# Will this change to a Trainium2 kernel pass its check?

The kernel runs 3 model parts in a row (pythia1b, helium, granmoe) on the 8 cores of one Trainium2 chip. It is written with Tile and Bass and kept as a source tree under src/, which a build step joins into one file. The check builds it, runs it in the instruction-level simulator with the race detector on, and compares the outputs with a reference. The source before the change passes.

## The change

~~~diff
--- a/src/schedule.py
+++ b/src/schedule.py
@@ -68,15 +68,17 @@
         up.tiles(k, s, LATE, (6, 7))
         s.frees(k.mark["scores"], p.q, p.k)
     with Section(k) as s:
-        k.stream.run(s, granmoe_load.cache(k, "v"))
         tables.residual(k, s)
         rotation.spread(k, s)
     rotation.emit(k)
     with Section(k) as s:
         down.tiles(k, s, LATE, EVEN)
     k.x.scatter_parts(p.recv[LATE][0][:], p.part[LATE][0][:])
+    values = granmoe_load.cache(k, "v")
     with Section(k) as s:
-        down.tiles(k, s, LATE, ODD)
+        wait(k.nc.sync, down.tiles(k, s, LATE, ODD[:4]))
+        k.stream.run(s, values[:2])
+        down.tiles(k, s, LATE, ODD[4:])
     k.x.scatter_parts(p.recv[LATE][1][:], p.part[LATE][1][:])
 def late_exchange(k):
     p = k.py
@@ -84,7 +86,10 @@
         up.tiles(k, s, EARLY, (0,))
         wait(k.nc.vector, k.mark["hid", EARLY, 0])
         fold.tile_on_dve(k, s, LATE, 0)
-        up.tiles(k, s, EARLY, (1, 2, 3))
+        up.tiles(k, s, EARLY, (1, 2))
+        wait(k.nc.sync, (k.pe, k.pe.n))
+        k.stream.run(s, granmoe_load.cache(k, "v")[2:])
+        up.tiles(k, s, EARLY, (3,))
         fold.tile_on_dve(k, s, LATE, 1)
         up.tiles(k, s, EARLY, (4,))
     for j in range(2):
@@ -93,9 +98,10 @@
     nc, p = k.nc, k.py
     with Section(k) as s:
         last = [(f, *up.product(k, s, EARLY, f)) for f in (5, 6, 7)]
-        for one in last:
+        for one in last[:2]:
             up.finish(k, s, EARLY, *one)
         gains = helium_norm.gains(k, s, 0)
+        up.finish(k, s, EARLY, *last[2])
         odd_weights(k, s, gains[0], last[-1][-1])
         gains += helium_norm.gains(k, s, 1)
         nc.scalar.preload_act_table(ACT.Sqrt)
@@ -109,7 +115,9 @@
         gate.finish(k, s, made, roots[0])
     rows.send(k, p.late_rows, p.rows[LATE])
     with Section(k) as s:
-        down.tiles(k, s, EARLY, EVEN[:4])
+        down.tiles(k, s, EARLY, EVEN)
+    k.x.scatter_parts(p.recv[EARLY][0][:], p.part[EARLY][0][:])
+    with Section(k) as s:
         helium_down.tiles(k, s, range(8))
     k.x.scatter_parts(k.he.recv[0][:], k.he.part[0][:])
     with Section(k) as s:
@@ -127,24 +135,21 @@
 def granmoe(k):
     p, he = k.py, k.he
     with Section(k) as s:
-        down.tiles(k, s, EARLY, EVEN[4:5])
+        down.tiles(k, s, EARLY, ODD[:1])
         helium_fold.tile(k, s, 0)
     k.x.send(k.gr.y1[:], he.own[0][:, LAST], repeat="R p t -> S p R t")
     k.x.scatter_parts(he.recv[1][:], he.part[1][:])
     with Section(k) as s:
         k.nc.scalar.preload_act_table(ACT.Sqrt)
-        down.tiles(k, s, EARLY, EVEN[5:])
-        down.tiles(k, s, EARLY, ODD[:2])
+        down.tiles(k, s, EARLY, ODD[1:5])
         h, squared = granmoe_norm.rows(k, s)
         root = granmoe_norm.root(k, s, squared)
         there = granmoe_project.emit(k, s, h, root)
-    k.x.scatter_parts(p.recv[EARLY][0][:], p.part[EARLY][0][:])
     with Section(k) as s:
-        down.tiles(k, s, EARLY, ODD[2:3])
+        down.tiles(k, s, EARLY, ODD[5:6])
         new, _ = granmoe_project.turn(k, s, there)
-        down.tiles(k, s, EARLY, ODD[3:4])
+        down.tiles(k, s, EARLY, ODD[6:])
         folded = helium_fold.tile_on_dve(k, s, 1)
-        down.tiles(k, s, EARLY, ODD[4:])
         helium_fold.arrived(k, s)
     k.x.scatter_parts(p.recv[EARLY][1][:], p.part[EARLY][1][:])
     with Section(k) as s:
~~~

## Review

The change moves the loads of the cache "v" and the down tiles in src/schedule.py. How do late_exchange, helium and granmoe read before the change?

~~~text
$ cat -n src/schedule.py | sed -n '81,160p'
81	def late_exchange(k):
82	    p = k.py
83	    with Section(k) as s:
84	        up.tiles(k, s, EARLY, (0,))
85	        wait(k.nc.vector, k.mark["hid", EARLY, 0])
86	        fold.tile_on_dve(k, s, LATE, 0)
87	        up.tiles(k, s, EARLY, (1, 2, 3))
88	        fold.tile_on_dve(k, s, LATE, 1)
89	        up.tiles(k, s, EARLY, (4,))
90	    for j in range(2):
91	        k.x.gather_tiles(p.y[j][:], p.own[LATE][j][:])
92	def helium(k):
93	    nc, p = k.nc, k.py
94	    with Section(k) as s:
95	        last = [(f, *up.product(k, s, EARLY, f)) for f in (5, 6, 7)]
96	        for one in last:
97	            up.finish(k, s, EARLY, *one)
98	        gains = helium_norm.gains(k, s, 0)
99	        odd_weights(k, s, gains[0], last[-1][-1])
100	        gains += helium_norm.gains(k, s, 1)
101	        nc.scalar.preload_act_table(ACT.Sqrt)
102	        wait(nc.scalar, last[-1][-1])
103	        total = helium_norm.squares(k, s)
104	        roots = []
105	        made = gate.products(k, s, gains, {
106	            6: lambda _: rows.turn(k, s, p.own[LATE], (0, 1), p.rows[LATE], p.rows[LATE][:, :, 0]),
107	            10: lambda _: roots.append(helium_norm.root(k, s, total)),
108	        })
109	        gate.finish(k, s, made, roots[0])
110	    rows.send(k, p.late_rows, p.rows[LATE])
111	    with Section(k) as s:
112	        down.tiles(k, s, EARLY, EVEN[:4])
113	        helium_down.tiles(k, s, range(8))
114	    k.x.scatter_parts(k.he.recv[0][:], k.he.part[0][:])
115	    with Section(k) as s:
116	        helium_down.tiles(k, s, range(8, 16))
117	        output.zeros(k, s)
118	def odd_weights(k, s, here, up_done):
119	    wait(k.nc.sync, here)
120	    marks = k.stream.run(s, helium_load.gate_up(k, 1))
121	    for half in range(2):
122	        k.mark["weights", 8 + 4 * half] = marks[2 * half:2 * half + 2]
123	    k.stream.run(s, helium_load.down(k) + granmoe_load.output(k))
124	    wait(k.nc.gpsimd, up_done)
125	    wait(k.nc.sync, keys.pad(k, s))
126	    k.stream.run(s, granmoe_load.cache(k, "k") + granmoe_load.projections(k))
127	def granmoe(k):
128	    p, he = k.py, k.he
129	    with Section(k) as s:
130	        down.tiles(k, s, EARLY, EVEN[4:5])
131	        helium_fold.tile(k, s, 0)
132	    k.x.send(k.gr.y1[:], he.own[0][:, LAST], repeat="R p t -> S p R t")
133	    k.x.scatter_parts(he.recv[1][:], he.part[1][:])
134	    with Section(k) as s:
135	        k.nc.scalar.preload_act_table(ACT.Sqrt)
136	        down.tiles(k, s, EARLY, EVEN[5:])
137	        down.tiles(k, s, EARLY, ODD[:2])
138	        h, squared = granmoe_norm.rows(k, s)
139	        root = granmoe_norm.root(k, s, squared)
140	        there = granmoe_project.emit(k, s, h, root)
141	    k.x.scatter_parts(p.recv[EARLY][0][:], p.part[EARLY][0][:])
142	    with Section(k) as s:
143	        down.tiles(k, s, EARLY, ODD[2:3])
144	        new, _ = granmoe_project.turn(k, s, there)
145	        down.tiles(k, s, EARLY, ODD[3:4])
146	        folded = helium_fold.tile_on_dve(k, s, 1)
147	        down.tiles(k, s, EARLY, ODD[4:])
148	        helium_fold.arrived(k, s)
149	    k.x.scatter_parts(p.recv[EARLY][1][:], p.part[EARLY][1][:])
150	    with Section(k) as s:
151	        rows.turn(k, s, he.own, (0, 1), he.rows, he.rows[:, :, :, 0], folded)
152	        folded = fold.tile(k, s, EARLY, 0)
153	    rows.send_tiles(k, he.rows)
154	    with Section(k) as s:
155	        turned = keys.pairs(k, s, range(12))
156	        wait(k.nc.sync, turned[5])
157	        rows.turn(k, s, p.own[EARLY], (0,), p.rows[EARLY][0], p.rows[EARLY][0][:, :, 0], folded)
158	        there = granmoe_scores.emit(k, s, turned)
159	        folded = fold.tile(k, s, EARLY, 1)
160	        there = granmoe_mix.turn(k, s, there)
~~~

The file list of the tree is still unknown. Which files stand in src/?

~~~text
$ wc -l src/*
    1 src/NAME
  206 src/build.py
   38 src/common/arena.py
   22 src/common/banks.py
   13 src/common/constants.py
   29 src/common/evacuate.py
   39 src/common/exchange.py
    8 src/common/fold.py
   22 src/common/kernel.py
    8 src/common/matmul.py
    9 src/common/names.py
   57 src/common/order.py
   15 src/common/rms.py
   25 src/common/rows.py
   31 src/common/setup.py
   20 src/common/softmax.py
   23 src/common/stream.py
    7 src/common/transpose.py
   36 src/common/vectors.py
    9 src/common/warm.py
    7 src/granmoe/config.py
   23 src/granmoe/keys.py
   18 src/granmoe/load.py
   35 src/granmoe/mix.py
   19 src/granmoe/norm.py
   33 src/granmoe/output.py
   30 src/granmoe/plan.py
   45 src/granmoe/project.py
   25 src/granmoe/rotation.py
   17 src/granmoe/scores.py
    5 src/helium/config.py
   20 src/helium/down.py
   22 src/helium/fold.py
   54 src/helium/gate.py
   10 src/helium/load.py
   33 src/helium/norm.py
   22 src/helium/plan.py
   15 src/main.py
   12 src/pythia1b/config.py
   20 src/pythia1b/down.py
   24 src/pythia1b/fold.py
   31 src/pythia1b/load.py
   31 src/pythia1b/mix.py
   76 src/pythia1b/norm.py
   53 src/pythia1b/plan.py
   90 src/pythia1b/project.py
   17 src/pythia1b/rotary.py
   29 src/pythia1b/scores.py
   30 src/pythia1b/tables.py
   30 src/pythia1b/up.py
  179 src/schedule.py
 1673 total
~~~

The change touches the stream, Section, wait, down, up, gains and the exchange order; 51 files are listed by name. How do Section, wait and mark handle semaphores in src/common/order.py?

~~~text
$ cat -n src/common/order.py | sed -n '1,57p'
1	class Count:
2	    def __init__(self, tc, name):
3	        self.name, self.sem = name, tc.alloc_semaphore(name)
4	        self.n = 0
5	        self.entry = 0
6	        self.seen = {}
7	    def up(self, inst, after=None, by=1):
8	        if after is not None and after[1] > after[0].entry:
9	            inst.wait_op(after[0].sem, after[1] - after[0].entry, "sem-ge")
10	        inst.then_inc(self.sem, by)
11	        self.n += by
12	        return self, self.n
13	def flat(marks):
14	    for mark in marks:
15	        if isinstance(mark, list):
16	            yield from flat(mark)
17	        elif mark is not None:
18	            yield mark
19	def wait(engine, *marks):
20	    for mark in flat(marks):
21	        count, value = mark
22	        if value > count.entry and value > count.seen.get(engine, 0):
23	            engine.wait_ge(count.sem, value - count.entry)
24	            count.seen[engine] = value
25	class Section:
26	    def __init__(self, k):
27	        self.k, self.done, self.last, self.constants = k, {}, {}, {}
28	    def __enter__(self):
29	        for count in self.k.counts:
30	            count.entry = count.n
31	            count.seen = {}
32	        self.guard = self.k.tc.tile_critical(done=self.done)
33	        self.guard.__enter__()
34	        self.banks = {}
35	        self.k.section = self
36	        return self
37	    def frees(self, mark, *tensors):
38	        count, value = mark
39	        assert value > count.entry, "a mark from before this section"
40	        for t in tensors:
41	            before = self.last.get((t.name, count.name))
42	            self.last[t.name, count.name] = (count, max(value, before[1] if before else 0), t)
43	    def __exit__(self, *exc):
44	        if exc[0] is None:
45	            for bank in self.banks.values():
46	                for mark in flat([bank.free]):
47	                    if mark[1] > mark[0].entry:
48	                        self.frees(mark, bank.tensor)
49	            for count, value, t in self.last.values():
50	                self.done.setdefault((count.sem, value - count.entry), []).append(t[:])
51	            for count in self.k.counts:
52	                if count.n > count.entry:
53	                    self.done.setdefault((count.sem, count.n - count.entry), [])
54	            if self.done:
55	                self.done[next(iter(self.done))].extend(t[:] for t in self.constants.values())
56	            self.k.section = None
57	        return self.guard.__exit__(*exc)
~~~

Marks older than the section's entry cause no wait in src/common/order.py (lines 8 and 22), and frees goes into the section's done map. How does the stream in src/common/stream.py queue its loads and count them?

~~~text
$ cat -n src/common/stream.py | sed -n '1,23p'
1	from src.common.order import Count, wait
2	LANES = 8
3	class Stream:
4	    def __init__(self, k):
5	        self.nc = k.nc
6	        self.lanes = [Count(k.tc, f"lane{i}") for i in range(LANES)]
7	        self.last = [None] * LANES
8	        self.turn = 0
9	    def load(self, s, tensor, dst, src, queue=None):
10	        i = self.turn % LANES
11	        self.turn += 1
12	        queue = queue or self.nc.sync
13	        wait(queue, self.last[i])
14	        self.last[i] = self.lanes[i].up(queue.dma_start(out=dst, in_=src), by=16)
15	        s.frees(self.last[i], tensor)
16	        return self.last[i]
17	    def batch(self, s, count, loads, queue):
18	        for _, dst, src in loads:
19	            mark = count.up(queue.dma_start(out=dst, in_=src), by=16)
20	        s.frees(mark, *(tensor for tensor, _, _ in loads))
21	        return mark
22	    def run(self, s, loads):
23	        return [self.load(s, tensor, dst, src) for tensor, dst, src in loads]
~~~

Stream.load (lines 9 to 16) calls wait on the last mark of its lane ahead of the dma_start; a mark from before the section gives no wait. Where does src/granmoe/plan.py place v, and over which offsets?

~~~text
$ cat -n src/granmoe/plan.py | sed -n '1,30p'
1	from src.common.names import BF, F32, P
2	from src.granmoe.config import K, KEYS, PAIRS, ROWS
3	class Plan:
4	    def __init__(self, k):
5	        a = k.arena.place
6	        self.w_q = a("tail", 0, "g_w_q", [P, K, P], BF, (0, 10))
7	        self.w_kv = a("tail", 2048, "g_w_kv", [P, K, P], BF, (0, 10))
8	        self.rot = a("tail", 4096, "g_rot", [P, 3, P], BF, (0, 10))
9	        self.sel = a("small", 384, "g_sel", [P, 2, P], BF, (0, 6))
10	        self.swp = a("small", 896, "g_swp", [P, 2, P], BF, (0, 6))
11	        self.angles = a("tail", 4864, "g_angles", [P, 64], BF, (5, 6))
12	        self.angle_row = a("tail", 4992, "g_angle_row", [1, 64], BF, (0, 6))
13	        self.w_o = a("mlp", 36864, "g_w_o", [P, 1024], BF, (8, 10))
14	        self.keys = [a("hm", 3072 * j, f"g_keys{j}", [P, 24, 64], BF, (8, 9)) for j in range(3)]
15	        self.v = [a("att", 5376 + 3072 * j, f"g_v{j}", [P, 24, 64], BF, (5, 10)) for j in range(3)]
16	        self.kt = a("early", 0, "g_kt", [P, PAIRS, KEYS], BF, (9, 10))
17	        self.y1 = a("small", 0, "g_y1", [P, K, ROWS], BF, (0, 11))
18	        self.sq = a("early", 14720, "g_sq", [P, K, ROWS], BF, (10, 10))
19	        self.h = a("early", 15104, "g_h", [P, K, ROWS], BF, (10, 10))
20	        self.root = a("early", 15488, "g_root", [P, ROWS], F32, (10, 10))
21	        self.qkv = a("early", 15584, "g_qkv", [P, 2, ROWS], BF, (10, 10))
22	        self.qb = a("early", 15680, "g_qb", [P, PAIRS * 52], BF, (10, 10))
23	        self.vn = a("early", 16928, "g_vn", [ROWS, 64], BF, (10, 10))
24	        self.p = a("early", 17056, "g_p", [48, KEYS], BF, (10, 10))
25	        self.pt = a("early", 17728, "g_pt", [P, 3, 48], BF, (10, 10))
26	        self.mix = a("early", 18016, "g_mix", [P, ROWS], BF, (10, 10))
27	        self.y2 = a("early", 18112, "g_y2", [P, K, ROWS], BF, (11, 11))
28	        self.rows = a("early", 18496, "g_rows", [ROWS, 1024], BF, (11, 11))
29	        self.soft = a("early", 20544, "g_soft", [48, 4], F32, (10, 10))
30	        self.recv = a("small", 3072, "g_recv", [P, 8, 192], BF, (0, 11))
~~~

The v tensors lie at att 5376 plus 3072 per index (line 15), with phases 5 to 10. Which pythia tensors share att, hid, part or early, by src/pythia1b/plan.py?

~~~text
$ cat -n src/pythia1b/plan.py | sed -n '1,53p'
1	from src.common.names import BF, F32, P
2	from src.pythia1b.config import FF_TILES, HALF, K, Q, ROWS
3	class Plan:
4	    def __init__(self, k):
5	        a = k.arena.place
6	        self.w_k = a("early", 0, "w_k", [P, K, 256], BF, (0, 2))
7	        self.w_q = a("early", 8192, "w_q", [P, K, 256], BF, (0, 2))
8	        self.w_v = a("early", 16384, "w_v", [P, K, 256], BF, (0, 2))
9	        self.x = [a("early", 24576 + 4096 * i, f"x{i}", [P, 2048], BF, (0, 1)) for i in range(3)]
10	        self.xt = a("early", 36864, "xt", [P, K, ROWS], BF, (1, 2))
11	        self.ha = a("early", 49152, "ha", [P, K, ROWS + 2], BF, (1, 2))
12	        self.hm = a("hm", 0, "hm", [P, K, ROWS + 2], BF, (1, 6))
13	        self.w_o = a("mlp", 0, "w_o", [P, 2, 2048], BF, (0, 10))
14	        self.w_up = [a("mlp", 8192 * (1 + i), f"w_up{i}", [P, 4, 1024], BF, (0, 6)) for i in range(4)]
15	        self.w_down = [a("mlp", 8192 * (5 + i), f"w_down{i}", [P, 2, 2048], BF, (0, 10)) for i in range(4)]
16	        self.stats = a("att", 14208, "stats", [P, 2, 4, 6], F32, (1, 2))
17	        self.sums = a("att", 14400, "sums", [P, 2], F32, (1, 2))
18	        self.junk = a("att", 5376, "junk", [P, 2048], BF, (1, 1))
19	        self.mv = a("att", 14496, "mv", [P, 2, 3], F32, (1, 2))
20	        self.var = a("att", 14528, "var", [P, 2, 2], F32, (1, 2))
21	        self.split = a("att", 14560, "split", [P, 2, 2, 3], BF, (1, 2))
22	        self.mean = a("part", 6144, "mean_bc", [P, ROWS], F32, (2, 8))
23	        self.root = a("part", 7680, "root_bc", [P, ROWS], F32, (2, 8))
24	        self.tmp = [a("part", 9216 + 1536 * i, f"tmp{i}", [P, ROWS], F32, (2, 2)) for i in range(2)]
25	        self.pre = [a("part", 9216 + 768 * i, f"pre{i}", [P, HALF], F32, (3, 8)) for i in range(4)]
26	        self.folded = a("const", 1632, "folded", [P, 14, 2], F32, (2, 6))
27	        self.up_bias = a("const", 1760, "up_bias", [P, FF_TILES, 2], F32, (2, 6))
28	        self.soft = a("const", 1536, "soft", [Q, 4, 4], F32, (3, 4))
29	        self.bias = a("const", 1600, "bias_od", [P, 2], F32, (0, 11))
30	        self.xc = a("att", 2304, "xc", [P, 3, 256], BF, (1, 6))
31	        self.angle_rows = a("att", 1536, "angle_rows", [Q, 2, P], BF, (0, 1))
32	        self.angles = a("part", 2048, "angles", [Q, 4, 4, 32], BF, (0, 2))
33	        self.xct = a("att", 0, "xct", [P, 2, ROWS], BF, (0, 11))
34	        self.cos = a("att", 3840, "cos", [64, ROWS], BF, (0, 2))
35	        self.sin = a("att", 4608, "sin", [64, ROWS], BF, (0, 2))
36	        self.k = a("att", 5376, "k", [P, 2, ROWS], BF, (2, 4))
37	        self.q = a("att", 6912, "q", [P, 2, ROWS], BF, (2, 4))
38	        self.v = a("att", 8448, "v", [P, 3, 256], BF, (2, 4))
39	        self.vt = a("part", 0, "vt", [P, 2, ROWS], BF, (2, 4))
40	        self.turn = a("att", 9984, "turn", [64, 2, ROWS], F32, (2, 2))
41	        self.p = [a("att", 9984 + 768 * i, f"p{i}", [Q, ROWS], BF, (3, 4)) for i in range(4)]
42	        self.pt = [a("att", 3840, "pt_early", [P, 2, HALF], BF, (4, 4)), a("att", 13056, "pt_late", [P, 3, HALF], BF, (4, 4))]
43	        self.mix = [a("att", 1536, "mix_early", [P, 2, HALF], BF, (4, 10)), a("att", 4608, "mix_late", [P, 2, HALF], BF, (4, 5))]
44	        self.hid = [[a("hid", 3072 * (1 - h) + 384 * f, f"hid{h}{f}", [P, HALF], BF, (4, 5) if h else (6, 10)) for f in range(FF_TILES)] for h in range(2)]
45	        self.part = [[a("part", 3072 * j, f"part{h}{j}", [P, 8, HALF], BF, (5, 6) if h else (9, 11)) for j in range(2)] for h in range(2)]
46	        self.recv = [None, [a("late", 3072 * j, f"recv1{j}", [P, 8, HALF], BF, (0, 6)) for j in range(2)]]
47	        self.recv[0] = [a(*at, f"recv0{j}", [P, 8, HALF], BF, life) for j, (at, life) in enumerate(((("att", 2304), (7, 11)), (("mlp", 24576), (10, 11))))]
48	        self.y = [a("late", 6144 + 3072 * j, f"y{j}", [P, 8, HALF], BF, (0, 10)) for j in range(2)]
49	        self.own = [[a("small", 6144 + 768 * (1 - h) + 384 * j, f"own{h}{j}", [P, HALF], BF, (5, 11)) for j in range(2)] for h in range(2)]
50	        self.seen = a("const", 1824, "seen", [1, 16], BF, (0, 1))
51	        self.acc = [a("early", 29824, "acc0", [P, 4, HALF], F32, (10, 10)), a("early", 56320, "acc1", [P, 4, HALF], F32, (6, 6))]
52	        self.rows = [[a("mlp", 16384 + 4096 * j, f"rows0{j}", [Q, 2, 8, P], BF, (10, 11)) for j in range(2)], a("small", 8448, "rows1", [Q, 2, 1, 256], BF, (6, 11))]
53	        self.late_rows = k.nc.dram_tensor("late_rows", [Q, 2, 8, 256], BF)
~~~

recv0 of EARLY lies at att 2304, next to v. Which helium tensors lie in part, att, mlp or early, by src/helium/plan.py?

~~~text
$ cat -n src/helium/plan.py | sed -n '1,22p'
1	from src.common.names import BF, F32, P
2	from src.helium.config import FF, ROWS, UNITS
3	class Plan:
4	    def __init__(self, k):
5	        a = k.arena.place
6	        self.w_gate = [a("early", 28160 * j, f"w_gate{j}", [P, 8, UNITS], BF, (3, 8)) for j in range(2)]
7	        self.w_up = [a("early", 28160 * j + 14080, f"h_w_up{j}", [P, 8, UNITS], BF, (3, 8)) for j in range(2)]
8	        self.w_down = [a("mlp", 8192 * (1 + i), f"h_w_down{i}", [P, 2, 2048], BF, (8, 9)) for i in range(3)]
9	        self.w_down.append(a("mlp", 32768, "h_w_down3", [P, 1, 2048], BF, (8, 9)))
10	        self.g = [a("early", 56320 + 768 * i, f"g{i}", [P, ROWS], F32, (8, 8)) for i in range(2)]
11	        self.u = [a("early", 57856 + 768 * i, f"u{i}", [P, ROWS], F32, (8, 8)) for i in range(2)]
12	        self.root = a("early", 59392, "root", [P, ROWS], F32, (8, 8))
13	        self.sq = [a("hm", 9216 + 1536 * i, f"sq{i}", [P, 4, ROWS], BF, (8, 8)) for i in range(2)]
14	        self.acc = [a("small", at, f"h_acc{i}", [P, 2, ROWS], F32, (8, 8)) for i, at in enumerate((9472, 1408))]
15	        self.sums = a("small", 11008, "h_sums", [P, ROWS], BF, (8, 8))
16	        self.seen = a("small", 9472, "h_seen", [1, 16], BF, (10, 10))
17	        self.h = [a("part", 3072 * j, f"h{j}", [P, 8, ROWS], BF, (8, 8)) for j in range(2)]
18	        self.hid = [a("hid", 384 * f, f"h_hid{f}", [P, ROWS], BF, (8, 9)) for f in range(len(FF))]
19	        self.part = [a("part", 6144 + 3072 * j, f"h_part{j}", [P, 8, ROWS], BF, (9, 10)) for j in range(2)]
20	        self.recv = [a("late", 3072 * j, f"h_recv{j}", [P, 8, ROWS], BF, (9, 11)) for j in range(2)]
21	        self.own = [a("small", 7680 + 384 * j, f"h_own{j}", [P, ROWS], BF, (10, 11)) for j in range(2)]
22	        self.rows = a("mlp", 8192, "h_rows", [96, 2, 2, 8, P], BF, (10, 11))
~~~

Offsets so far: v0 to v2 span att 5376 to 14592 and recv00 spans att 2304 to 5376, so they meet at 5376. What does src/pythia1b/up.py do in product, finish and tiles, on which engines and with which marks, frees and banks?

~~~text
$ cat -n src/pythia1b/up.py | sed -n '1,30p'
1	from src.common import matmul
2	from src.common.names import ACT, ALU, P
3	from src.common.order import wait
4	from src.pythia1b import norm
5	from src.pythia1b.config import HALF, K, LATE, columns
6	def product(k, s, half, f):
7	    p = k.py
8	    bank = k.banks.next(s)
9	    first = columns(half).start
10	    n = HALF + 2 if half == LATE else HALF
11	    pairs = [(p.w_up[c // 4][:, c % 4, f * P:(f + 1) * P], p.hm[:, c, first:first + n]) for c in range(K)]
12	    done = matmul.group(k, bank, bank.f[:, 0:n], pairs)
13	    s.frees(done, p.hm, *p.w_up)
14	    return bank, done
15	def finish(k, s, half, f, bank, done):
16	    nc, p = k.nc, k.py
17	    pre, kept, m = p.pre[f % 4], p.folded[:, 6 + f, :], None
18	    if half == LATE:
19	        wait(nc.vector, done)
20	        m = k.dve.up(nc.vector.tensor_tensor(out=kept, in0=bank.f[:, HALF:HALF + 2], in1=p.up_bias[:, f, :], op=ALU.add))
21	        s.frees(m, p.up_bias)
22	    m = norm.centre(k, bank, done, HALF, columns(half), pre, kept[:, 0:1], m, k.mark.get(("pre", f % 4)))
23	    wait(nc.scalar, m)
24	    there = k.act.up(nc.scalar.activation(out=p.hid[half][f][:], in_=pre[:], func=ACT.Gelu_apprx_tanh, bias=kept[:, 1:2], scale=1.0))
25	    k.mark["hid", half, f] = k.mark["pre", f % 4] = there
26	    s.frees(there, p.hid[half][f], pre, p.folded)
27	    s.frees(m, p.mean, p.root, p.folded)
28	def tiles(k, s, half, which):
29	    for f in which:
30	        finish(k, s, half, f, *product(k, s, half, f))
~~~

What does src/helium/norm.py do in gains, squares and root, and on which engines?

~~~text
$ cat -n src/helium/norm.py | sed -n '1,33p'
1	from src.common import rms, setup
2	from src.common.names import ACT, ALU
3	from src.common.order import wait
4	from src.helium.config import EPS, K, ROWS
5	def gains(k, s, j):
6	    nc, p = k.nc, k.he
7	    marks = [k.dve.up(nc.vector.tensor_scalar_mul(p.h[j][:, r, :], k.py.y[j][:, r, :], k.col("helium_g_m", 2 * r + j))) for r in range(8)]
8	    s.frees(marks[-1], k.py.y[j])
9	    return marks
10	def squares(k, s):
11	    nc, p = k.nc, k.he
12	    read, total = [None, None], None
13	    for c in range(4):
14	        j, r = divmod(4 * c, 8)
15	        sq, acc = p.sq[c % 2], p.acc[min(c, 1)]
16	        wait(nc.scalar, read[c % 2])
17	        there = k.act.up(nc.scalar.activation(out=sq[:], in_=k.py.y[j][:, r:r + 4, :], func=ACT.Square))
18	        s.frees(there, k.py.y[j])
19	        wait(nc.vector, there, total)
20	        read[c % 2] = total = k.dve.up(nc.vector.tensor_tensor(out=acc[:], in0=sq[:, 0:2, :], in1=sq[:, 2:4, :], op=ALU.add))
21	        if c:
22	            total = k.dve.up(nc.vector.tensor_tensor(out=p.acc[0][:], in0=p.acc[0][:], in1=acc[:], op=ALU.add), after=total)
23	    total = k.dve.up(nc.vector.tensor_tensor(out=p.sums[:], in0=p.acc[0][:, 0, :], in1=p.acc[0][:, 1, :], op=ALU.add), after=total)
24	    s.frees(total, *p.sq, *p.acc)
25	    return total
26	def root(k, s, total):
27	    p = k.he
28	    bank = k.banks.next(s)
29	    done = rms.add_squares(k, bank.f[:, 0:ROWS], [p.sums[:]], True, True, bank.free, total)
30	    s.frees(done, p.sums)
31	    there = rms.inverse_root(k, bank, done, bank.f[:, 0:ROWS], p.root[:], 128 * K, setup.eps_column(k, EPS), ACT.Silu)
32	    s.frees(there, p.root)
33	    return there
~~~

gains runs on nc.vector (line 7 of src/helium/norm.py) and odd_weights makes nc.sync wait for gains[0] ahead of loads over mlp 8192 to 36864, where w_up still lies. Hazards: that wait no longer follows finish of tile 7; part and att overlaps; lane counts; exchange order. On which engine, behind which wait, does norm.centre run?

~~~text
$ grep -rnE 'def centre|def |wait\(|nc\.(vector|scalar|gpsimd|sync|tensor)' src/pythia1b/norm.py
5:def statistics(k, i):
8:        m = k.dve.up(nc.vector.bn_stats(out=p.stats[:, i, c, :], in_=p.x[i][:, 512 * c:512 * c + 512]))
9:    return k.dve.up(nc.vector.bn_aggr(out=p.var[:, i, :], in_=p.stats[:, i]), after=m)
10:def statistics_on_act(k, s):
12:    act = nc.scalar
18:def turn(k, s, i, h, reader):
27:def emit(k, s):
29:    act, dve = nc.scalar, nc.vector
44:def root(k, s, first, last):
47:    wait(nc.scalar, first)
48:    k.act.up(nc.scalar.activation(out=p.mv[:, 0, 0:2], in_=p.var[:, :, 1], func=ACT.Sqrt, bias=eps, scale=1.0))
49:    rooted = k.act.up(nc.scalar.activation(out=p.mv[:, 0, 2:3], in_=p.sums[:, 1:2], func=ACT.Sqrt, bias=eps, scale=1.0 / 2048), after=last)
50:    nc.scalar.preload_act_table(ACT.Exp)
51:    k.dve.up(nc.vector.tensor_scalar_mul(p.mv[:, 1, 0:2], p.var[:, :, 0], -1.0), after=first)
52:    m = k.dve.up(nc.vector.reciprocal(out=p.mv[:, 0, :], in_=p.mv[:, 0, :]), after=rooted)
53:    m = k.dve.up(nc.vector.tensor_copy(out=p.split[:, :, 0, :], in_=p.mv[:]), after=m)
54:    m = k.dve.up(nc.vector.tensor_tensor(out=p.split[:, :, 1, :], in0=p.mv[:], in1=p.split[:, :, 0, :], op=ALU.subtract), after=m)
57:def spread(k, s, m):
60:    for v, out, engine in ((1, p.mean, nc.scalar), (0, p.root, nc.scalar)):
62:        wait(nc.tensor, bank.free, m)
66:                inst = nc.tensor.matmul(bank.f[:, P * i:P * (i + 1)], lhsT=column, rhs=k.use(k.ident)[:], start=part == 0, stop=part == 1)
72:def centre(k, bank, done, n, rows, tmp, weight, *marks):
74:    wait(nc.vector, done, *marks)
75:    bank.free = m = k.dve.up(nc.vector.scalar_tensor_tensor(out=tmp[:, 0:n], in0=p.mean[:, rows], scalar=weight, in1=bank.f[:, 0:n], op0=ALU.mult, op1=ALU.add))
76:    return k.dve.up(nc.vector.tensor_tensor(out=tmp[:, 0:n], in0=tmp[:, 0:n], in1=p.root[:, rows], op=ALU.mult), after=m)
~~~

What does src/helium/load.py return for gate_up and down, how many loads, and into which tensors?

~~~text
$ cat -n src/helium/load.py | sed -n '1,10p'
1	from src.common.names import P
2	def tiles(ap):
3	    return ap.rearrange("(k p) n -> p k n", p=P)
4	def gate_up(k, j):
5	    both = ((k.he.w_gate[j], "helium_w_gate"), (k.he.w_up[j], "helium_w_up"))
6	    return [(t, t[:, r:r + 4, :], k.ins[name][:, :].rearrange("(r j p) n -> j p r n", j=2, p=P)[j, :, r:r + 4, :]) for r in (0, 4) for t, name in both]
7	def down(k):
8	    p, w = k.he, k.ins["helium_w_down"]
9	    loads = [(p.w_down[i], p.w_down[i][:], tiles(w[256 * i:256 * i + 256, :])) for i in range(3)]
10	    return loads + [(p.w_down[3], p.w_down[3][0:112, 0, :], w[768:880, :])]
~~~

centre waits on nc.vector for the up product (line 74 of src/pythia1b/norm.py), so DVE passed product 7 ahead of gains[0] before; h_w_down 0 to 3 come from helium_load.down and overlap w_up. Does matmul.group in src/common/matmul.py count its mark on nc.tensor and wait only for the bank?

~~~text
$ cat -n src/common/matmul.py | sed -n '1,8p'
1	from src.common.order import wait
2	def group(k, bank, out, pairs, *marks):
3	    nc = k.nc
4	    wait(nc.tensor, bank.free, *marks)
5	    last = len(pairs) - 1
6	    for i, (left, right) in enumerate(pairs):
7	        inst = nc.tensor.matmul(out, lhsT=left, rhs=right, start=i == 0, stop=i == last)
8	    return k.pe.up(inst)
~~~

group counts only its last matmul on k.pe (line 8 of src/common/matmul.py). The open question now is whether the check reports the unordered loads over w_up.

## Verdict

1. The change splits the v loads, scatters EARLY part 0 earlier, and puts gains(0) ahead of up.finish of tile 7.
2. Before, centre (src/pythia1b/norm.py line 74) made nc.vector wait for product 7, and gains[0] (src/helium/norm.py line 7) followed on nc.vector. Through src/schedule.py line 119, nc.sync thus started behind product 7.
3. Now gains[0] follows finish of tiles 5 and 6 alone, so that wait proves products 5 and 6. Line 123 then loads h_w_down at mlp 8192 to 36864. w_up spans 8192 to 40960 (src/pythia1b/plan.py line 14), and product 7 reads all four w_up tensors.
4. Nothing read restores the order: line 124 holds gpsimd, line 125 comes after the loads, and lane waits know DMAs only.
5. v0 to v2 span att 5376 to 14592; recv00 ends at 5376; the earlier tenants of the v bytes end by phase 4 and those of the recv00 bytes by phase 6. Lane turns keep their order.
6. The earlier scatter follows gains on both y tensors; its remote ordering was not read through and stays open, likely harmless.
7. The heaviest risk is step 3: h_w_down is written while product 7 may read w_up, a data race.

Forecast: data race.

## The check

~~~text
tile_stack_pythia1b_helium_granmoe.py: 49 modules, 1522 lines
E   concourse.bass_interp.WorkerRaceCondition: Worker process crashed during simulation: 1 (exit code 1), 2 (exit code 1), 3 (exit code 1), 4 (exit code 1), 5 (exit code 1), 6 (exit code 1), 7 (exit code 1), 8 (exit code 1)
E   Worker 1 raised bass_rust.RaceCondition: Single-core race (core 0)
E   WRITE(timed_kernel/h_w_down0_198) without proper synchronization with prior op READ(timed_kernel/w_up0_113) which is PE instruction #655, but this WRITE is only synchronized with PE instructions through #654. The current op is SDMA packets on HWDGE queue of SP (qSPDynamicHW) engines 0,1,2,3,4,5,6,7,8,9,10,11,12,13,14,15 (#44 on engine 0).
E   Prior Instruction I-1589 :  PE Matmult wait:S[act]>=48 out=[dt.float32@bank3_set:[[512, 128], [1, 192]]] in=[dt.bfloat16@timed_kernel/hm_111_set:[[6176, 128], [1, 192]], dt.bfloat16@timed_kernel/w_up0_113_set+896:[[4096, 128], [1, 128]]] start_tensor_calc=True stop_tensor_calc=False tile_size=(128, 128) tile_position=(0, 0)  layer=timed_kernel
E   Current Instruction I-1633 :  SP DMACopy wait:S[pe]>=64 out=[dt.bfloat16@timed_kernel/h_w_down0_198_set:[[4096, 128], [2048, 2], [1, 2048]]] in=[dt.bfloat16@helium_w_down_set:[[2048, 128], [262144, 2], [1, 2048]]] queue=qSPDynamicHW mode=Copy oob_is_err=True cce_op=AluOpType.bypass single_packet=False ant_dge_precooked=True  update:S[lane0]+=16 layer=timed_kernel
E   Prior READ AP: PhysicalAccessPattern(ap=[[4096, 128], [1, 128]], offset=896, dtype=dt.bfloat16, dynamic_ap_info=None, memref='timed_kernel/w_up0_113', memsetref='timed_kernel/w_up0_113_set', shape_register=None, bass_ap=None)
E   Current WRITE AP: PhysicalAccessPattern(ap=[[4096, 128], [2048, 2], [1, 2048]], offset=0, dtype=dt.bfloat16, dynamic_ap_info=None, memref='timed_kernel/h_w_down0_198', memsetref='timed_kernel/h_w_down0_198_set', shape_register=None, bass_ap=None)
E   Shadow view of prior READ:771
E   Shadow view of current WRITE:1210
E   Prior Instruction Traceback:
E     File "test_sim_stack_pythia1b_helium_granmoe.py", line 1161, in test_tile_stack_pythia1b_helium_granmoe
E       _rtest()
E     File "test_sim_stack_pythia1b_helium_granmoe.py", line 867, in test_tile_stack_pythia1b_helium_granmoe
E       _ret = tile_stack_pythia1b_helium_granmoe_kernel(tc, ins, outs)
E     File "src/main.py:15, in tile_stack_pythia1b_helium_granmoe_kernel
E       schedule__run(tc, ins, outs)
E     File "src/schedule.py:28, in schedule__run
E       schedule__helium(k)
E     File "src/schedule.py:100, in schedule__helium
E       last = [(f, *pythia1b_up__product(k, s, pythia1b_config__EARLY, f)) for f in (5, 6, 7)]
E     File "src/pythia1b/up.py:12, in pythia1b_up__product
E       done = common_matmul__group(k, bank, bank.f[:, 0:n], pairs)
E     File "src/common/matmul.py:7, in common_matmul__group
E       inst = nc.tensor.matmul(out, lhsT=left, rhs=right, start=i == 0, stop=i == last)
E   Current Instruction Traceback:
E     File "test_sim_stack_pythia1b_helium_granmoe.py", line 1161, in test_tile_stack_pythia1b_helium_granmoe
E       _rtest()
E     File "test_sim_stack_pythia1b_helium_granmoe.py", line 867, in test_tile_stack_pythia1b_helium_granmoe
E       _ret = tile_stack_pythia1b_helium_granmoe_kernel(tc, ins, outs)
E     File "src/main.py:15, in tile_stack_pythia1b_helium_granmoe_kernel
E       schedule__run(tc, ins, outs)
E     File "src/schedule.py:28, in schedule__run
E       schedule__helium(k)
E     File "src/schedule.py:105, in schedule__helium
E       schedule__odd_weights(k, s, gains[0], last[-1][-1])
E     File "src/schedule.py:131, in schedule__odd_weights
E       k.stream.run(s, helium_load__down(k) + granmoe_load__output(k))
E     File "src/common/stream.py:23, in run
E       return [self.load(s, tensor, dst, src) for tensor, dst, src in loads]
E     File "src/common/stream.py:14, in load
E       self.last[i] = self.lanes[i].up(queue.dma_start(out=dst, in_=src), by=16)
E   caused by RuntimeError: in instruction I-1633: OpDebugInfo(OpDebugInfoData { op_name: None, tensorizer_id: None, filename: Some("tile_stack_pythia1b_helium_granmoe.py"), lineno: Some(187), bass_funcname: Some("common_stream__Stream.load"), kernel_name: Some("test_tile_stack_pythia1b_helium_granmoe:timed_kernel"), 
E   (The other workers' errors are in this exception's `raised`, and on stderr.)
1 failed
~~~

## Finding the cause

The run answered that the check reports the loads: RaceCondition names h_w_down0 against w_up0, PE matmul 655 against 654. The earlier scatter into recv00 stays open. Which lines read or write xc, mix and cos, tenants of att 2304 to 5376?

~~~text
$ grep -rnE 'p\.xc\b|\.mix\[|p\.cos\b|p\.sin\b|\.pt\[|recv\[' src
src/schedule.py:20:    targets = [*k.py.recv[LATE], *k.py.recv[EARLY], *k.py.y, k.gr.y1, *k.he.recv, k.gr.recv, k.he.rows, *k.py.rows[EARLY]]
src/schedule.py:76:    k.x.scatter_parts(p.recv[LATE][0][:], p.part[LATE][0][:])
src/schedule.py:82:    k.x.scatter_parts(p.recv[LATE][1][:], p.part[LATE][1][:])
src/schedule.py:119:    k.x.scatter_parts(p.recv[EARLY][0][:], p.part[EARLY][0][:])
src/schedule.py:122:    k.x.scatter_parts(k.he.recv[0][:], k.he.part[0][:])
src/schedule.py:141:    k.x.scatter_parts(he.recv[1][:], he.part[1][:])
src/schedule.py:154:    k.x.scatter_parts(p.recv[EARLY][1][:], p.part[EARLY][1][:])
src/common/setup.py:16:    nc.vector.memset(k.gr.recv[:], 0.0)
src/common/fold.py:7:    first = k.dve.up(nc.vector.tensor_tensor(out=acc[:], in0=recv[:, 0:4, :], in1=recv[:, 4:8, :], op=ALU.add))
src/pythia1b/down.py:8:    pairs = [(p.w_o[:, m, cols], p.mix[half][:, m, :]) for m in range(HEAD_TILES)]
src/pythia1b/down.py:19:    s.frees(done, p.w_o, *p.w_down, p.mix[half], *p.hid[half])
src/pythia1b/mix.py:14:    dst = p.pt[half][:].rearrange("p j (h q) -> p j h q", h=2)
src/pythia1b/mix.py:26:        pairs = [(p.v[0:n, j, m * P:(m + 1) * P], p.pt[half][0:n, j, :]) for j, n in key_tiles(half)]
src/pythia1b/mix.py:28:        there = evacuate.copy(k, nc.scalar, bank, done, p.mix[half][:, m, :], bank.f[:, 0:HALF])
src/pythia1b/mix.py:30:    s.frees(there, p.mix[half])
src/pythia1b/mix.py:31:    s.frees(done, p.v, p.pt[half])
src/pythia1b/tables.py:9:    for h, t in enumerate((p.cos, p.sin)):
src/pythia1b/tables.py:24:        pairs = [(bank.b[:, i * P:(i + 1) * P], p.xc[:, i, j * P:(j + 1) * P]) for i in range(3)]
src/pythia1b/tables.py:27:        s.frees(done, p.xc)
src/pythia1b/project.py:87:    s.frees(turned_q, p.q, p.cos, p.sin, p.turn)
src/pythia1b/plan.py:47:        self.recv[0] = [a(*at, f"recv0{j}", [P, 8, HALF], BF, life) for j, (at, life) in enumerate(((("att", 2304), (7, 11)), (("mlp", 24576), (10, 11))))]
src/pythia1b/fold.py:7:    recv, out, acc = p.recv[half][j], p.own[half][j], p.acc[half]
src/pythia1b/fold.py:19:    recv, out = p.recv[half][j], p.own[half][j]
src/pythia1b/fold.py:20:    done = fold.parts(k, bank, bank.f[:, 0:HALF], [recv[:, r, :] for r in range(8)])
src/pythia1b/load.py:15:        pool.tensor_copy(out=p.xc[:, i, :], in_=p.x[i][:, bass.ds(first, 256)])
src/pythia1b/rotary.py:12:    own = k.pool.up(nc.gpsimd.tensor_tensor(out=p.turn[:, 0, :], in0=t[0:TURNED, 0, :], in1=p.cos[:], op=ALU.mult))
src/pythia1b/rotary.py:14:    bank.free = k.dve.up(nc.vector.tensor_tensor(out=p.turn[:, 1, :], in0=bank.f[0:TURNED, 0:ROWS], in1=p.sin[:], op=ALU.mult))
src/granmoe/mix.py:11:    evacuate.copy(k, nc.vector, bank, done, p.pt[:, 0:2, :], bank.b[:, 0:96])
src/granmoe/mix.py:12:    there = evacuate.copy(k, nc.vector, bank, done, p.pt[0:65, 2, :], bank.b[0:65, 96:144])
src/granmoe/mix.py:23:            inst = nc.tensor.matmul(bank.f[:, 4 * i:4 * i + 4], lhsT=v, rhs=p.pt[0:n, j, 4 * i:4 * i + 4], start=j == 0, stop=j == 2)
src/granmoe/mix.py:30:            there = count.up(copy(out=p.mix[64 * g:64 * g + 64, d:ROWS:2], in_=src))
src/granmoe/output.py:12:        done = matmul.group(k, bank, bank.f[:, ROWS * d:ROWS * (d + 1)], [(p.w_o[:, P * d:P * (d + 1)], p.mix[:])], there)
src/granmoe/output.py:13:    sent = evacuate.copy(k, nc.vector, bank, done, p.recv[:, 0], bank.f[:, 0:K * ROWS])
src/granmoe/output.py:18:    k.x.send_home(recv[:], lambda r: [(recv[:, r], recv[:, 0])])
src/granmoe/output.py:22:    done = fold.parts(k, bank, bank.f[:, 0:K * ROWS], [p.recv[:, r, :] for r in range(8)])
src/helium/fold.py:6:    s.frees(k.pool.up(k.nc.gpsimd.tensor_copy(out=p.seen[:], in_=p.recv[1][0:1, 0, 0:16])), p.seen, p.recv[1])
src/helium/fold.py:10:    done, m = fold.parts_on_dve(k, acc, p.recv[j])
src/helium/fold.py:12:    s.frees(done, p.recv[j])
src/helium/fold.py:18:    done = fold.parts(k, bank, bank.f[:, 0:ROWS], [p.recv[j][:, r, :] for r in range(8)])
src/helium/fold.py:20:    s.frees(done, p.recv[j])
~~~

What does src/schedule.py hold now in lines 82 to 136, and which line of odd_weights can take the wait on the last up product?

~~~text
$ cat -n src/schedule.py | sed -n '82,136p'
82	    k.x.scatter_parts(p.recv[LATE][1][:], p.part[LATE][1][:])
83	def late_exchange(k):
84	    p = k.py
85	    with Section(k) as s:
86	        up.tiles(k, s, EARLY, (0,))
87	        wait(k.nc.vector, k.mark["hid", EARLY, 0])
88	        fold.tile_on_dve(k, s, LATE, 0)
89	        up.tiles(k, s, EARLY, (1, 2))
90	        wait(k.nc.sync, (k.pe, k.pe.n))
91	        k.stream.run(s, granmoe_load.cache(k, "v")[2:])
92	        up.tiles(k, s, EARLY, (3,))
93	        fold.tile_on_dve(k, s, LATE, 1)
94	        up.tiles(k, s, EARLY, (4,))
95	    for j in range(2):
96	        k.x.gather_tiles(p.y[j][:], p.own[LATE][j][:])
97	def helium(k):
98	    nc, p = k.nc, k.py
99	    with Section(k) as s:
100	        last = [(f, *up.product(k, s, EARLY, f)) for f in (5, 6, 7)]
101	        for one in last[:2]:
102	            up.finish(k, s, EARLY, *one)
103	        gains = helium_norm.gains(k, s, 0)
104	        up.finish(k, s, EARLY, *last[2])
105	        odd_weights(k, s, gains[0], last[-1][-1])
106	        gains += helium_norm.gains(k, s, 1)
107	        nc.scalar.preload_act_table(ACT.Sqrt)
108	        wait(nc.scalar, last[-1][-1])
109	        total = helium_norm.squares(k, s)
110	        roots = []
111	        made = gate.products(k, s, gains, {
112	            6: lambda _: rows.turn(k, s, p.own[LATE], (0, 1), p.rows[LATE], p.rows[LATE][:, :, 0]),
113	            10: lambda _: roots.append(helium_norm.root(k, s, total)),
114	        })
115	        gate.finish(k, s, made, roots[0])
116	    rows.send(k, p.late_rows, p.rows[LATE])
117	    with Section(k) as s:
118	        down.tiles(k, s, EARLY, EVEN)
119	    k.x.scatter_parts(p.recv[EARLY][0][:], p.part[EARLY][0][:])
120	    with Section(k) as s:
121	        helium_down.tiles(k, s, range(8))
122	    k.x.scatter_parts(k.he.recv[0][:], k.he.part[0][:])
123	    with Section(k) as s:
124	        helium_down.tiles(k, s, range(8, 16))
125	        output.zeros(k, s)
126	def odd_weights(k, s, here, up_done):
127	    wait(k.nc.sync, here)
128	    marks = k.stream.run(s, helium_load.gate_up(k, 1))
129	    for half in range(2):
130	        k.mark["weights", 8 + 4 * half] = marks[2 * half:2 * half + 2]
131	    k.stream.run(s, helium_load.down(k) + granmoe_load.output(k))
132	    wait(k.nc.gpsimd, up_done)
133	    wait(k.nc.sync, keys.pad(k, s))
134	    k.stream.run(s, granmoe_load.cache(k, "k") + granmoe_load.projections(k))
135	def granmoe(k):
136	    p, he = k.py, k.he
~~~

xc is read by transposes in src/pythia1b/tables.py line 24, mix by down line 8, and gains on both y tensors stand ahead of the EARLY scatter, so it is likely safe. odd_weights line 131 lacks a wait on product 7. Does a wait on up_done between lines 130 and 131 let the kernel pass?

The check names the write of h_w_down0 by the SP queue against the read of w_up0 by PE instruction 655; the write knows PE through 654 only. The tensors share mlp bytes. src/schedule.py line 100 issues product 7, whose matmuls read w_up, and line 131 loads h_w_down. Line 127 makes nc.sync wait for gains[0]. Before the change gains[0] followed finish of tile 7 on nc.vector, and centre (src/pythia1b/norm.py line 74) waited there for product 7. The change put gains(0) on line 103, ahead of that finish on line 104, so gains[0] proves products 5 and 6 alone. The gpsimd wait for up_done on line 132 comes after the loads and does not hold them back.

~~~diff
--- a/src/schedule.py
+++ b/src/schedule.py
@@ -128,6 +128,7 @@
     marks = k.stream.run(s, helium_load.gate_up(k, 1))
     for half in range(2):
         k.mark["weights", 8 + 4 * half] = marks[2 * half:2 * half + 2]
+    wait(k.nc.sync, up_done)
     k.stream.run(s, helium_load.down(k) + granmoe_load.output(k))
     wait(k.nc.gpsimd, up_done)
     wait(k.nc.sync, keys.pad(k, s))
~~~

The kernel likely passes: nc.sync waits for product 7 on k.pe before it loads h_w_down and g_w_o over w_up, while the loads of gate_up still start at gains[0]. The remaining doubt is a second fault that the first race hid, for example in the earlier scatter into recv00.

~~~text
tile_stack_pythia1b_helium_granmoe.py: 49 modules, 1523 lines
Relative error of output 0 in the simulator: 3.685e-03
Relative error of output 1 in the simulator: 4.546e-03
Relative error of output 2 in the simulator: 4.608e-03
1 passed
~~~

## Why

In src/schedule.py, helium issues up products 5, 6 and 7, whose matmuls read w_up, and odd_weights loads h_w_down over mlp bytes of w_up on nc.sync. That queue waited for gains[0], a mark of nc.vector. The change put gains(0) ahead of up.finish of tile 7, whose centre makes nc.vector wait for product 7, so gains[0] no longer covered that product. The check raised RaceCondition: the write of h_w_down0 knew PE through 654, and the read of w_up0 was 655. With only wait(k.nc.sync, up_done) added before the down loads, the changed kernel passed, which bears this out.

The h_w_down loads held when nc.sync waited for product 7, through gains[0] behind its centre (before the change) or through up_done (after the patch), and h_w_down0 raced when gains[0] stood ahead of that centre without the direct wait.

Read before the verdict: src/schedule.py:81-160, src/common/order.py:1-57, src/common/stream.py:1-23, src/granmoe/plan.py:1-30, src/pythia1b/plan.py:1-53, src/helium/plan.py:1-22, src/pythia1b/up.py:1-30, src/helium/norm.py:1-33, src/helium/load.py:1-10, src/common/matmul.py:1-8.
